# Will this change to a Trainium2 kernel pass its check?

The kernel runs 3 model parts in a row (opt350, modernb, gemma1b) on the 8 cores of one Trainium2 chip. It is written with Tile and Bass and kept as a source tree under src/, which a build step joins into one file. The check builds it, runs it in the instruction-level simulator with the race detector on, and compares the outputs with a reference. The source before the change passes.

## The change

~~~diff
--- a/src/common/exchange.py
+++ b/src/common/exchange.py
@@ -30,4 +30,8 @@
     def arrive(self, name):
         total, outs = self.sent.pop(name)
         self.cc.wait_inc(self.sems[name], total, acquire=outs)
+        if name in ("o_part0", "o_x11", "m_partf", "o_part1"):
+            with self.tc.tile_critical(name=f"probe_{name}"):
+                for k in range(2, 17, 2):
+                    self.tc.nc.sync.wait_ge(self.sems[name].sem, k)
 
~~~

## Review

The change adds waits on the sync engine inside a critical section in arrive of src/common/exchange.py, for values 2 to 16 in steps of 2. How does this file allocate the semaphores, send, and count the total?

~~~text
$ cat -n src/common/exchange.py | sed -n '1,60p'
1	from concourse import mybir
2	from concourse.libnrt import CoreAddress, get_dma_mask_from_physical, logical_to_physical_core_id
3	from src.common.base import CORES, GROUPS
4	CORES_OF_NODE = 128
5	class Exchange:
6	    def __init__(self, ctx, names, outs):
7	        self.tc, self.names, self.sent = ctx.tc, names, {}
8	        self.outs = outs
9	    def open(self, stack):
10	        outs = [out for out in self.outs]
11	        self.cc = stack.enter_context(self.tc.collective(replica_groups=GROUPS, shared_outs=outs, sems=len(self.names)))
12	        self.sems = dict(zip(self.names, self.cc.sems))
13	    def send(self, name, out, in_, *, gather=None, scatter=None, sizes=None):
14	        inc = self.cc.remote_dma_broadcast_einops(out, in_, remote_sem=self.sems[name], repeat=gather, rearrange=scatter, sizes=sizes)
15	        total, outs = self.sent.get(name, (0, []))
16	        self.sent[name] = (total + inc, outs + [out])
17	    def collect(self, name, parts):
18	        sem, tc = self.sems[name], self.tc
19	        for arm in tc.SwitchCoreId([mybir.EngineType.Pool], n=CORES_OF_NODE):
20	            rank = arm.logical % CORES
21	            root = logical_to_physical_core_id(arm.logical - rank, arm.node_id_4)
22	            to = CoreAddress.from_physical(root)
23	            mask = get_dma_mask_from_physical(arm.pa.phys, root)
24	            for slot, in_ in parts:
25	                self.cc.remote_dma(slot(rank), in_, remote_sem=sem, pid=to.pnc, routing_id=to.rid, dma_engine_mask=mask)
26	            if rank == 0:
27	                senders = (logical_to_physical_core_id(arm.logical + r, arm.node_id_4) for r in range(CORES))
28	                total = sum(get_dma_mask_from_physical(sender, root).bit_count() for sender in senders)
29	                self.cc.wait_inc(sem, total * len(parts), acquire=[slot(r) for slot, _ in parts for r in range(CORES)])
30	    def arrive(self, name):
31	        total, outs = self.sent.pop(name)
32	        self.cc.wait_inc(self.sems[name], total, acquire=outs)
~~~

The file opens one semaphore per name through tc.collective; send sums the increments and arrive waits for the total through cc.wait_inc. Where in src are arrive, send, collect and Exchange used, and for which of the four probed names?

~~~text
$ grep -rnE 'arrive\(|\.send\(|\.collect\(|Exchange\(|o_part|o_x11|m_partf' src
src/opt350/proj.py:8:    ctx.exchange.send(f"o_mix{b.i}", out, in_, scatter="R p (S t) -> S p R t", sizes=dict(S=8))
src/opt350/proj.py:9:    ctx.exchange.arrive(f"o_mix{b.i}")
src/opt350/proj.py:37:    ctx.exchange.send(f"o_x1{b.i}", ctx.arena(f"o_x1R{b.i}")[:], ctx.arena(f"o_x1T{b.i}")[:], gather="R p k t -> S p R k t")
src/opt350/proj.py:38:    ctx.exchange.arrive(f"o_x1{b.i}")
src/opt350/plan.py:43:        Buf(f"o_part{i}", (128, b.groups, D), BF16, f"o_ffn{i}", f"o_ffn{i}", over=f"o_x1R{i}"),
src/opt350/plan.py:44:        Buf(f"o_partR{i}", (128, b.groups, D), BF16, "o_qkv0", f"o_sum{i}"),
src/opt350/finish.py:8:    partR, x1, y = A(f"o_partR{i}"), A(f"o_x1{i}"), A(f"o_y{i}")
src/opt350/finish.py:26:    ctx.exchange.collect(f"y0{b.i}", [(slot, ctx.arena(f"o_y{b.i}")[:])])
src/opt350/ffn.py:22:    hT, w, part = A(f"o_hT{b.i}"), A("o_wdown"), A(f"o_part{b.i}")
src/opt350/ffn.py:34:    out, in_ = ctx.arena(f"o_partR{b.i}")[:], ctx.arena(f"o_part{b.i}")[:]
src/opt350/ffn.py:35:    ctx.exchange.send(f"o_part{b.i}", out, in_, scatter="R (S r) g c -> S (R r) g c", sizes=dict(S=8))
src/opt350/ffn.py:36:    ctx.exchange.arrive(f"o_part{b.i}")
src/gemma1b/finish.py:7:    ctx.exchange.collect("g_parts", [(lambda r: parts[:, r], ctx.arena("g_part")[:])])
src/gemma1b/ffn.py:11:    ctx.exchange.send("g_mix", mixR[:].rearrange("p r k b -> p r (k b)"), mixT[:].rearrange("p j c b -> p (j c b)"), gather="R p f -> S p R f")
src/gemma1b/ffn.py:12:    ctx.exchange.arrive("g_mix")
src/modernb/plan.py:11:    Buf("m_partf", (96, 256), BF16, "m_ffnf", "m_ffnf"),
src/modernb/finish.py:8:    ctx.exchange.collect(f"y1{s.name}", [(slot(j), y[32 * j : 32 * j + own]) for j in range(ROWS.ranges)])
src/modernb/ffn.py:52:    nc.vector.tensor_copy(out=A("m_partf")[:], in_=ps[:])
src/modernb/ffn.py:53:    ctx.exchange.send("m_partf", A("m_partRf")[:], A("m_partf")[:], gather="R p c -> S p R c")
src/modernb/ffn.py:54:    ctx.exchange.arrive("m_partf")
src/modernb/ffn.py:67:        ctx.exchange.send("m_share", A(f"m_h2R{s.name}")[:], A(f"m_h2T{s.name}")[:], gather="R p k t -> S p R k t")
src/modernb/ffn.py:68:    ctx.exchange.arrive("m_share")
src/modernb/ffn.py:89:    ctx.exchange.send("m_part", A("m_partR")[:], part[:], scatter="R (S r) g c -> S (R r) g c", sizes=dict(S=8))
src/modernb/ffn.py:90:    ctx.exchange.arrive("m_part")
src/modernb/keys.py:10:    ctx.exchange.send("m_keys0", A("m_yall")[:], out[:], gather="R v c -> S (R v) c")
src/modernb/keys.py:22:    ctx.exchange.send(name, ctx.arena(f"m_all{s.name}")[:], flat, gather="R p f -> S p R f")
src/modernb/keys.py:23:    ctx.exchange.arrive(name)
src/schedule.py:122:    return Exchange(ctx, ["o_mix0", "o_x10", "o_part0", "m_keys0", "o_mix1", "o_x11", "o_part1", "m_partf", "y00"], outs + [ctx.y0[0][:, :]])
src/schedule.py:127:    return Exchange(ctx, ["g_mix", "m_keys1", "g_parts", "m_share", "m_part", "y01", "y10", "y11"], outs)
src/common/exchange.py:30:    def arrive(self, name):
~~~

The grep showed that all four probed names belong to the exchange of line 122 in src/schedule.py. Where does the library define wait_inc, tile_critical, wait_ge and the collective, so that the meaning of these waits can be read?

~~~text
$ grep -rnE 'def (wait_inc|tile_critical|wait_ge|collective|remote_dma_broadcast_einops|remote_dma_broadcast|wait_op)\b' lib/concourse
(library or docs, not printed)
~~~

The grep pointed to lib/concourse/tile.py line 727 for wait_inc. What does wait_inc there do with the semaphore?

~~~text
$ cat -n lib/concourse/tile.py | sed -n '700,779p'
(library or docs, not printed)
~~~

Tile's lines showed that a wait_inc on one of the collective's own semaphores (not a kept one), without block_collective, executes nothing itself and that later accesses to the buffers in acquire= wait for the arrivals. Which pages of docs describe a critical section?

~~~text
$ grep -rnE 'tile_critical|critical section|MonotonicSemaphore|monotonic' docs
(library or docs, not printed)
~~~

Where does src use tile_critical, wait_ge or engine sync, so that the queue the new waits stand on can be followed?

~~~text
$ grep -rnE 'tile_critical|wait_ge|\.sync\b|EngineType\.SP|remote_dma|tile_position|priority' src
src/opt350/finish.py:32:        ctx.nc.sync.dma_start(out=ctx.outs[0][b.cols, :], in_=ctx.y0[b.i][:, :])
src/opt350/load.py:15:        ctx.stream.load(f"o_x{i}", [(out[:, c], src[:, c]) for c in (slice(0, 512), slice(512, 1024))], (nc.sync, nc.scalar)[i])
src/opt350/load.py:18:        ctx.stream.load(f"o_w{name}", [(A(f"o_w{name}")[:], src)], (nc.scalar, nc.sync, nc.sync)[n])
src/gemma1b/tiled.py:37:            ctx.nc.tensor.matmul(out=out, lhsT=lhsT, rhs=rhs, start=i == 0, stop=i == n - 1, tile_position=(0, 32 * j))
src/gemma1b/attention.py:23:                    nc.tensor.matmul(out=out[rows, :w], lhsT=qT[:, c, b], rhs=rhs, start=c == 0, stop=c == 1, tile_position=(0, rows.start))
src/gemma1b/attention.py:73:            nc.tensor.matmul(out=out[rows], lhsT=lhsT, rhs=rhs, start=i == 0, stop=i == CH, tile_position=(0, 32 * b))
src/gemma1b/ffn.py:44:                nc.tensor.matmul(out=ps[32 * j : 32 * j + 32, n], lhsT=hT[:, k], rhs=w[n][:, k, j * FT : (j + 1) * FT], start=k == 0, stop=k == KC - 1, tile_position=(0, 32 * j))
src/gemma1b/load.py:43:            nc.tensor.matmul(out=ps[32 * j : 32 * j + 32, :width], lhsT=ctx.consts.row_pick[:4, i, :32], rhs=raw[:, at : at + width], start=True, stop=True, tile_position=(0, 32 * j))
src/gemma1b/qkv.py:15:            nc.tensor.matmul(out=out, lhsT=ident[:96, 32 * src : 32 * src + 32], rhs=y[:, col : col + n], start=done == 0, stop=done + n == width, tile_position=(0, 32 * j))
src/gemma1b/qkv.py:55:                nc.tensor.matmul(out=ps[32 * j : 32 * j + 32], lhsT=hT[:, k], rhs=wq[:, k, HD * j : HD * j + HD] if n == 4 else wkv[:, k, j], start=k == 0, stop=k == KC - 1, tile_position=(0, 32 * j))
src/modernb/tables.py:19:        nc.tensor.matmul(out=ps[32 * j : 32 * j + 32], lhsT=ctx.consts.ident[:32, :32], rhs=raw[:], start=True, stop=True, tile_position=(0, 32 * j))
src/modernb/finish.py:13:            ctx.nc.sync.dma_start(out=ctx.outs[1][rows, :], in_=ctx.y1[rows, :])
src/modernb/attention.py:10:        ctx.nc.tensor.matmul(out=mix[rows, head // 2], lhsT=lhsT, rhs=rhs, start=True, stop=True, tile_position=(0, rows.start))
src/modernb/attention.py:22:            nc.tensor.matmul(out=sc[rows], lhsT=ident[:32, :32], rhs=ctx.m["window"][s.name][:], start=True, stop=False, tile_position=(0, 32 * j))
src/modernb/attention.py:26:                nc.tensor.matmul(out=sc[rows, 128 * c : 128 * c + 128], lhsT=qT[:, h, rows], rhs=k, start=False, stop=c == 2, tile_position=(0, 32 * j))
src/modernb/attention.py:47:                nc.tensor.matmul(out=mix[s.name][rows, h], lhsT=pt[u][:, c, rows], rhs=value, start=c == 0, stop=c == 2, tile_position=(0, 32 * j))
src/modernb/attention.py:77:        nc.tensor.matmul(out=sc[rows], lhsT=ident[:32, :32], rhs=ctx.m["window"]["f"][:], start=True, stop=False, tile_position=(0, 32 * j))
src/modernb/attention.py:80:            nc.tensor.matmul(out=sc[rows, h], lhsT=qf[:, 3 * h + j], rhs=both[:, 1, h, j, :6], start=False, stop=h == HH - 1, tile_position=(0, 32 * j))
src/common/stream.py:23:        engine = engine or ctx.nc.sync
src/common/stream.py:26:        with ctx.tc.tile_critical(name=f"load_{name}", done={(sem, 16 * len(transfers)): [ctx.arena(name)[:]]}):
src/common/lanes.py:26:        tiles = 3 if kw.get("tile_position") is not None and kw["lhsT"].shape[1] <= 32 else 1
src/common/lanes.py:38:    SKIP = ("dma_start", "preload_act_table_set", "partition_id", "wait_ge")
src/common/consts.py:23:        self.pid = self.nc.sync.partition_id()
src/common/tiled.py:19:            nc.tensor.matmul(out=out[rows.part(j)], lhsT=lhsT, rhs=rhs, start=first and i == 0, stop=last and i == n - 1, tile_position=(0, rows.m * j), skip_group_check=resume)
src/common/exchange.py:14:        inc = self.cc.remote_dma_broadcast_einops(out, in_, remote_sem=self.sems[name], repeat=gather, rearrange=scatter, sizes=sizes)
src/common/exchange.py:25:                self.cc.remote_dma(slot(rank), in_, remote_sem=sem, pid=to.pnc, routing_id=to.rid, dma_engine_mask=mask)
src/common/pipeline.py:19:            with self.ctx.tc.tile_critical(name=f"{self.name}{self.n}", done=done):
src/common/pipeline.py:24:                    engine.wait_ge(full, 1)
~~~

The grep in docs pointed to docs/trainium-docs/programming-models/02-tile.md line 118 for critical sections, and line 324 for waits on the kernel's own semaphore that, inside a critical section or with a register count, can be scheduled ahead of the increment. What does a section without done wait for, and which engines does it hold?

~~~text
$ cat -n docs/trainium-docs/programming-models/02-tile.md | sed -n '112,175p'
(library or docs, not printed)
~~~

The docs lines showed that, by default, every engine in the body of a section without done, here SP, waits at the entry for several kinds of earlier scheduled work, among them the wait_incs on slots of a collective. Line 324 says that a critical section's wait on the kernel's own semaphore can be scheduled ahead of its increment and hang. The open hazards are a semaphore race on partial counts, a total below 16, and SP blocked ahead of loads. The grep in src pointed to src/common/stream.py line 26 for the sections of the load queue, whose default engine at line 23 is sync. How do these loads stand on the sync queue, and what must complete before each of them?

~~~text
$ cat -n src/common/stream.py | sed -n '1,60p'
1	from concourse import mybir
2	from src.common.base import P
3	from src.common.lanes import At, columns
4	RUN = 512
5	RING = 12
6	RATE = 0.26e6
7	ISSUE = 0.4
8	START = 2.0
9	def split(cols, most=RUN):
10	    return next(r for r in range(min(most, cols), 0, -1) if cols % r == 0)
11	def matrix(out, src, rows=P):
12	    cols = src.shape[1]
13	    r = split(cols)
14	    view = src.rearrange("(k p) c -> p k c", p=rows)
15	    return [(out[:, :, at : at + r], view[:, :, at : at + r]) for at in range(0, cols, r)]
16	class Stream:
17	    def __init__(self, ctx):
18	        self.ctx, self.n, self.done, self.arrival, self.queue = ctx, 0, START, {}, {}
19	        self.ring = [ctx.tc.alloc_semaphore(f"stream{i}") for i in range(RING)]
20	    def load(self, name, transfers, engine=None, after=None):
21	        ctx, sem = self.ctx, self.ring[self.n % RING]
22	        self.n += 1
23	        engine = engine or ctx.nc.sync
24	        size = sum(columns(out) for out, _ in transfers) * transfers[0][0].shape[0] * 2
25	        self.done = self.arrival[name] = max(self.done, ctx.nc.busy["tensor"] + 2.0) + max(size / RATE, ISSUE * len(transfers))
26	        with ctx.tc.tile_critical(name=f"load_{name}", done={(sem, 16 * len(transfers)): [ctx.arena(name)[:]]}):
27	            if after is not None:
28	                section = ctx.tc.active_crit_inst
29	                info = mybir.DependencyInfo(mybir.DependencyClass.Sync, mybir.DependencyReason.DATA)
30	                ctx.tc.add_manual_dep(section, after.ins.name, info, reason="pace of the weight stream")
31	            for out, in_ in transfers:
32	                engine.dma_start(out=out, in_=in_).then_inc(sem, 16)
33	    def later(self, name, make):
34	        self.queue[name] = make
35	    def emit(self, name):
36	        arena, make = self.ctx.arena, self.queue.pop(name)
37	        here, arena.now = arena.now, arena.phase_of[arena.bufs[name].born]
38	        self.load(name, make(), after=self.ctx.nc.last_pe)
39	        arena.now = here
40	    def need(self, *names):
41	        assert not any(name in self.queue for name in names), f"{names} are needed before schedule.LOADS starts them"
42	        return At(max(self.arrival[name] for name in names))
~~~

The lines showed that load sections run on sync by default, with done values. Where does the Tile page state the order in which ready instructions and sections are placed?

~~~text
$ grep -rnE '[Ii]nstruction order|priorit|no_sync_barrier|reorder' docs/trainium-docs/programming-models/02-tile.md
(library or docs, not printed)
~~~

Line 110 of the Tile page says that by default Tile's scheduler simulates the engines to decide the order: among the instructions that are ready, each idle engine takes the one that ranks highest in priority, as a rule the earliest traced. Line 177 says of sections with done= that they can run ahead of earlier ordinary code that a wait in the body needs, unless a NoSync dependency or a no_sync_barrier keeps them behind it; line 324 says of a critical section's wait on the kernel's own semaphore that it can be scheduled ahead of the increment. Does src fix the order with manual_schedule, issue_after, no_sync_barrier or a scheduler option?

~~~text
$ grep -rnE 'manual_schedule|issue_after|no_sync_barrier|add_manual_dep|TileContext\(|sched|strict_bb|hold_ready' src
src/main.py:5:from src.schedule import run
src/common/stream.py:30:                ctx.tc.add_manual_dep(section, after.ins.name, info, reason="pace of the weight stream")
src/common/stream.py:41:        assert not any(name in self.queue for name in names), f"{names} are needed before schedule.LOADS starts them"
src/common/lanes.py:142:    return tc.manual_schedule(engines={E.PE, E.Activation, E.DVE})
~~~

The grep showed one manual_schedule, in src/common/lanes.py line 142, naming PE, Activation and DVE and not SP, and one add_manual_dep, for the paced loads of src/common/stream.py line 30. Which paced loads and stages lie around the four probed sends in the traced order?

~~~text
$ cat -n src/schedule.py | sed -n '14,79p'
14	from src.gemma1b import qkv as g_qkv
15	from src.modernb import attention as m_attention
16	from src.modernb import ffn as m_ffn
17	from src.modernb import finish as m_finish
18	from src.modernb import keys as m_keys
19	from src.modernb import load as m_load
20	from src.modernb import plan as m_plan
21	from src.modernb import qkv as m_qkv
22	from src.modernb import tables as m_tables
23	from src.modernb.config import FAST, SET0, SET1
24	from src.opt350 import attention, ffn, finish, load, proj, qkv
25	from src.opt350 import plan as opt_plan
26	from src.opt350.config import BLOCKS
27	B0, B1 = BLOCKS
28	PHASES = [
29	    ("o_load", "", "", ""),
30	    ("", "", "o_qkv0 o_attn0", ""),
31	    ("m_load_a", "o_proj0 o_gather0 o_ffn0", "o_xT1 gains0 windows o_qkv1 ropes o_attn1", ""),
32	    ("m_load_f g_load_k", "o_sum0 m_norm0 m_qkv0 m_keys0", "o_attn1b o_mix1 gains1 o_proj1 o_gather1", "g_tables"),
33	    ("g_load_w", "m_attnf m_projf m_ffnf m_sumf g_in", "o_ffn1", ""),
34	    ("", "g_qkv g_rope", "room o_y00 switch", "g_keys"),
35	    ("g_load_o", "g_scores g_mix", "o_sum1 m_norm1 m_qkv1 room2", ""),
36	    ("g_load_d", "g_swap g_proj", "m_keys1 o_y01", ""),
37	    ("", "g_up g_down g_out", "m_attn1 m_proj1 m_share m_ffn m_sum", "m_proj0"),
38	    ("", "", "m_out", ""),
39	]
40	PHASE_OF = {name: i for i, row in enumerate(PHASES) for names in row for name in names.split()}
41	NEEDS = {
42	    "o_gather0": "gains0", "m_norm0": "windows ropes", "o_y00": "o_sum0", "g_scores": "g_keys", "switch": "m_ffnf o_ffn1",
43	    "g_qkv": "g_tables", "g_keys": "m_sumf",
44	    "m_keys1": "switch", "g_swap": "switch", "g_up": "m_qkv1", "m_attn1": "m_keys0", "m_proj0": "attended0",
45	    "m_share": "m_proj0",
46	}
47	FASTER = {"g_up": "m_attn1", "m_ffn": "g_down", "m_sum": "g_out"}
48	REQUIRES = {name: f"{NEEDS.get(name, '')} {FASTER.get(name, '')}" for name in {**NEEDS, **FASTER}}
49	TURNS = {"o_ffn0": ("o_attn1b", "o_mix1")}
50	LOADS = {
51	    ("o_ffn0", 2): "m_wq",
52	    ("o_ffn0", 14): "m_wk",
53	    ("o_mix1", 1): "m_wv",
54	    ("o_ffn1", 2): "m_wo m_wgate m_wup m_wdown",
55	    ("m_attnf", 1): "g_wq g_wkv",
56	    ("m_sumf", 1): "g_k",
57	    ("g_qkv", 3): "g_v",
58	    ("g_keys", END): "g_wgate",
59	    ("g_rope", 2): "g_wo",
60	    ("g_mix", 3): "g_wdown g_wup",
61	}
62	def stages(ctx):
63	    attend1, attend1b, attend1c = attention.in_parts(ctx, B1)
64	    return {
65	        "o_qkv0": lambda: [ctx.consts.products(), qkv.transpose_x(ctx, B0), ctx.consts.more_products(), qkv.qkv(ctx, B0, ctx.columns.turn)],
66	        "o_attn0": lambda: [attention.attend(ctx, B0.tiles), proj.exchange_mix(ctx, B0)],
67	        "gains0": lambda: [load.early_gains(ctx, B0)],
68	        "gains1": lambda: [load.early_gains(ctx, B1)],
69	        "o_xT1": lambda: [qkv.transpose_x(ctx, B1)],
70	        "windows": lambda: [m_tables.windows(ctx)],
71	        "ropes": lambda: [m_tables.ropes(ctx)],
72	        "g_tables": lambda: [g_load.constants(ctx)],
73	        "o_qkv1": lambda: [qkv.qkv(ctx, B1)],
74	        "o_proj0": lambda: [proj.project(ctx, B0)],
75	        "o_gather0": lambda: [proj.gather_x1(ctx, B0)],
76	        "o_ffn0": lambda: [ffn.up(ctx, B0), ffn.down(ctx, B0), ffn.scatter_parts(ctx, B0)],
77	        "o_attn1": lambda: [attend1()],
78	        "o_attn1b": lambda: [attend1b()],
79	        "o_sum0": lambda: [finish.gains(ctx, B0), finish.finish(ctx, B0)],
~~~

The lines showed the paced loads, among them m_wq from step 2 of o_ffn0 and m_wo from step 2 of o_ffn1, while SP is outside the manual schedule, so the sections may stand ahead of loads on SP. How do the docs treat a wait whose value increments of several senders can reach?

~~~text
$ grep -rnE '(two|several|different|unordered|concurrent|multiple|both) (senders|engines|cores|queues|DMAs|increments|producers|updates).*(semaphore|wait)|increments? (from|by|of) (two|several|different|other|multiple)|SemaphoreRace|semaphore race' docs
(library or docs, not printed)
~~~

The docs lines showed no rule of the detector for several senders; line 152 of the DMA page says that a partial value leaves open what has landed, and that a wait for one DMA can pass early when another DMA in flight adds to the same semaphore. The numeric total of each exchange, the place of each section on SP, and the detector's rule for partial counts stay open. Does the check report a semaphore race, a deadlock or a pass?

## Verdict

1. The change adds, after the wait_inc of o_part0, o_x11, m_partf and o_part1, a section in which SP waits for counts 2, 4 and so on to 16 on the slot that peers raise.
2. Before, arrive declared the whole total with its acquired buffers; tile.py line 737 on makes that a marker, so later accesses to those buffers wait for the full count.
3. Access to data: the old wait_inc stays, so the reads of the acquired buffers keep their wait. No memory moves.
4. Order on SP: the section names no tile and has no added dependency. Line 324 of the Tile page says that a critical section's wait on the kernel's own semaphore can be scheduled ahead of its increment; the rule of line 177 stands in the list for sections with done=, which this one lacks. src/common/lanes.py line 142 fixes PE, Activation and DVE, not SP. The section therefore likely stands ahead of its wait_inc. Paced loads such as m_wo (src/schedule.py line 54) use SP by default and could end behind the probes, so a deadlock stays open for m_partf.
5. Counts: a section placed behind the wait_inc would wait for the total at its entry and likely pass. Placed ahead, its waits for partial counts can be met by increments of different peers, which nothing orders. The total was not printed; a total below 16 would hang.
6. The partial counts weigh most: o_part0 comes first, and its likely outcome is a semaphore race before a later hang. The detector's rule was not shown, so this stays open.

Forecast: semaphore race.

## The check

~~~text
tile_stack_opt350_modernb_gemma1b.py: 39 modules, 2014 lines
E   concourse.bass_interp.WorkerRaceCondition: Worker process crashed during simulation: 1 (exit code 1), 2 (exit code 1), 3 (exit code 1), 4 (exit code 1), 5 (exit code 1), 6 (exit code 1), 7 (exit code 1), 8 (exit code 1)
E   Worker 1 raised bass_rust.SemaphoreRace: core 5 (I-976) increments semaphore 121:collective_2_88 from 2 to 4 and is ordered neither after SP (I-984)'s wait for it >= 2 nor after core 0 (I-976) (incremented it to 2), which that wait counted: on hardware it may land first and be what that wait saw instead.
E   (The other workers' errors are in this exception's `raised`, and on stderr.)
1 failed
~~~

## Finding the cause

The check answered with a semaphore race: SP I-984 waits for 2 on collective_2_88, which core 0 and core 5 both can meet. Does check.log name the section, the order of I-976 and I-984, or further races on the other probed slots?

~~~text
$ grep -rnE 'SemaphoreRace|probe_|collective_2_|I-98[0-9]|[Dd]eadlock' check.log
31:bass_rust.SemaphoreRace: core 7 (I-976) increments semaphore 121:collective_2_88 from 2 to 4 and is ordered neither after SP (I-984)'s wait for it >= 2 nor after core 5 (I-976) (incremented it to 2), which that wait counted: on hardware it may land first and be what that wait saw instead.
47:bass_rust.SemaphoreRace: core 5 (I-976) increments semaphore 121:collective_2_88 from 2 to 4 and is ordered neither after SP (I-984)'s wait for it >= 2 nor after core 7 (I-976) (incremented it to 2), which that wait counted: on hardware it may land first and be what that wait saw instead.
63:bass_rust.SemaphoreRace: core 5 (I-976) increments semaphore 121:collective_2_88 from 2 to 4 and is ordered neither after SP (I-984)'s wait for it >= 2 nor after core 0 (I-976) (incremented it to 2), which that wait counted: on hardware it may land first and be what that wait saw instead.
79:bass_rust.SemaphoreRace: core 5 (I-976) increments semaphore 121:collective_2_88 from 2 to 4 and is ordered neither after SP (I-984)'s wait for it >= 2 nor after core 6 (I-976) (incremented it to 2), which that wait counted: on hardware it may land first and be what that wait saw instead.
93:bass_rust.SemaphoreRace: SP (I-984) waits for semaphore $121 collective_2_88 >= 2, which can be met by core 5 (I-976) (incremented it to 2) and also by core 2 (I-976) (incremented it to 4): on hardware the wait may pass after either.
109:bass_rust.SemaphoreRace: core 5 (I-976) increments semaphore 121:collective_2_88 from 2 to 4 and is ordered neither after SP (I-984)'s wait for it >= 2 nor after core 3 (I-976) (incremented it to 2), which that wait counted: on hardware it may land first and be what that wait saw instead.
125:bass_rust.SemaphoreRace: core 5 (I-976) increments semaphore 121:collective_2_88 from 2 to 4 and is ordered neither after SP (I-984)'s wait for it >= 2 nor after core 1 (I-976) (incremented it to 2), which that wait counted: on hardware it may land first and be what that wait saw instead.
141:bass_rust.SemaphoreRace: core 5 (I-976) increments semaphore 121:collective_2_88 from 2 to 4 and is ordered neither after SP (I-984)'s wait for it >= 2 nor after core 4 (I-976) (incremented it to 2), which that wait counted: on hardware it may land first and be what that wait saw instead.
156:E   Worker 1 raised bass_rust.SemaphoreRace: core 5 (I-976) increments semaphore 121:collective_2_88 from 2 to 4 and is ordered neither after SP (I-984)'s wait for it >= 2 nor after core 0 (I-976) (incremented it to 2), which that wait counted: on hardware it may land first and be what that wait saw instead.
~~~

The message shows 2 as one sender's increment, from 2 to 4, after another core had raised the count to 2. Where does lib/concourse define add_manual_dep and active_crit_inst or the size of the ring of slots, so that a section can be tied behind its wait_inc?

~~~text
$ grep -rnE 'def add_manual_dep|active_crit_inst|def no_sync_barrier|def critical_wait|NUM_COLLECTIVE|ring of|collective_sems' lib/concourse
(library or docs, not printed)
~~~

Line 177 of the Tile page was shown in part only: it gives the rule for sections with done= whose body waits for earlier ordinary work. What do the full lines around it say of the dependency and its alternatives?

~~~text
$ cat -n docs/trainium-docs/programming-models/02-tile.md | sed -n '176,184p'
(library or docs, not printed)
~~~

check.log lines 31 to 141 show one slot, each sender adding 2 and SP I-984 racing on each core; no line names a section or a deadlock. Line 177 of the Tile page, in the list for sections with done=, asks for NoSync dependencies so that a section does not run ahead of the ordinary code its body waits for. The grep pointed to lib/concourse/tile_rust.pyi line 675: which arguments does add_manual_dep take?

~~~text
$ cat -n lib/concourse/tile_rust.pyi | sed -n '672,690p'
(library or docs, not printed)
~~~

The grep pointed to lib/concourse/tile.py line 2337 for how slots are taken. How are slots taken there, and what does the count of a slot distinguish?

~~~text
$ cat -n lib/concourse/tile.py | sed -n '2336,2400p'
(library or docs, not printed)
~~~

The stub at line 675 takes an instruction, a name and an info; the ring's text says that the count of a slot does not distinguish a second transfer of one peer from the first of another, but those lines did not show whether the later collective reuses a probed slot. Does one wait for the total, placed behind the wait_inc, leave the count without ambiguity and without a hang?

The message names slot collective_2_88: SP I-984 waits for 2, core 0 raised it to 2 and core 5 from 2 to 4, both with I-976. The loop that the change added in arrive of src/common/exchange.py waits for 2, 4 and so on to 16, so its first wait needs one core's increment of 2. Nothing orders one core's send after another's, so either can meet it; check.log line 93 says so directly. The old wait_inc counts the total, which needs each sender. The section also has no added dependency on that wait_inc, so the scheduler may likely place it ahead, where SP waits in front of loads. The patch waits once for the total and ties the section behind the wait_inc.

~~~diff
--- a/src/common/exchange.py
+++ b/src/common/exchange.py
@@ -29,9 +29,10 @@
                 self.cc.wait_inc(sem, total * len(parts), acquire=[slot(r) for slot, _ in parts for r in range(CORES)])
     def arrive(self, name):
         total, outs = self.sent.pop(name)
-        self.cc.wait_inc(self.sems[name], total, acquire=outs)
+        arrived = self.cc.wait_inc(self.sems[name], total, acquire=outs)
         if name in ("o_part0", "o_x11", "m_partf", "o_part1"):
             with self.tc.tile_critical(name=f"probe_{name}"):
-                for k in range(2, 17, 2):
-                    self.tc.nc.sync.wait_ge(self.sems[name].sem, k)
+                info = mybir.DependencyInfo(mybir.DependencyClass.NoSync, mybir.DependencyReason.DATA)
+                self.tc.add_manual_dep(self.tc.active_crit_inst, arrived.ins.name, info, reason="arrivals")
+                self.tc.nc.sync.wait_ge(self.sems[name].sem, total)
 
~~~

The check likely passes: each section waits for a count that needs the increments of all senders, so no partial value remains, and the NoSync dependency keeps the section behind its wait_inc in scheduled order. The remaining risk is a hang or refusal from the section's place on SP.

~~~text
tile_stack_opt350_modernb_gemma1b.py: 39 modules, 2015 lines
Relative error of output 0 in the simulator: 4.240e-03
Relative error of output 1 in the simulator: 6.574e-03
Relative error of output 2 in the simulator: 9.404e-03
1 passed
~~~

The fix was run again with one part left out at a time (lines of the changed kernel):
- src/common/exchange.py:32: needed; without it: E   NameError: name 'arrived' is not defined
- src/common/exchange.py:35: needed; without it: E   concourse.bass_interp.WorkerRaceCondition: Worker process crashed during simulation: 1 (exit code 1), 2 (exit code 1), 3 (exit code 1), 4 (exit code 1), 5 (exit code 1), 6 (exit code 1), 7 (exit c

## Why

In src/common/exchange.py the changed arrive made SP wait for 2, 4 and so on to 16 on a slot's semaphore. In the failing run SP I-984 waited for collective_2_88 >= 2; on worker 1, core 0 raised it to 2 and core 5 from 2 to 4. The detector reported SemaphoreRace: core 5's increment was ordered neither after that wait nor after core 0's.

The passing patch put one wait for total in place of the loop and tied the section to its wait_inc by a NoSync dependency. Without the part at line 35 a WorkerRaceCondition came back. No printed run separates the two changes, so neither is isolated.

To carry away: here waits for partial counts of a slot that several cores raise failed, in a section without a dependency on its wait_inc, while waits for the sends' total held.

Read before the verdict: src/common/exchange.py:1-60, lib/concourse/tile.py:700-779, docs/trainium-docs/programming-models/02-tile.md:112-175, src/common/stream.py:1-60, src/schedule.py:14-79.
